# Will this change to a Trainium2 kernel pass its check?

The kernel runs 3 model parts in a row (stable3, qwenmoe, mobilellm) on the 8 cores of one Trainium2 chip. It is written with Tile and Bass and kept as a source tree under src/, which a build step joins into one file. The check builds it, runs it in the instruction-level simulator with the race detector on, and compares the outputs with a reference. The source before the change passes.

## The change

~~~diff
--- a/src/common/arena.py
+++ b/src/common/arena.py
@@ -14,7 +14,7 @@
     "ss_row": ([1, 48], F32), "ss_all": ([8, 48], F32), "h4a": ([128, 8, 48], BF16), "h4b": ([128, 48], BF16), "rdiag": ([48, 48], F32),
     "r4": ([128, 48], F32), "gate4": ([128, 144], F32), "up4": ([128, 144], F32), "silu4": ([128, 144], F32), "hid4": ([128, 3, 48], BF16),
     "part4": ([48, 1152], BF16), "got4": ([48, 8, 144], BF16), "y2": ([48, 144], BF16), "out2": ([48, 1152], BF16),
-    "got1": ([96, 2048], BF16), "ht2": ([128, 8, 192], BF16), "gotf": ([48, 8, 144], BF16), "gq": ([48, 1922], BF16),
+    "probe": ([128, 2], BF16), "probe_all": ([128, 8, 2], BF16), "got1": ([96, 2048], BF16), "ht2": ([128, 8, 192], BF16), "gotf": ([48, 8, 144], BF16), "gq": ([48, 1922], BF16),
     "out0": ([96, 2560], BF16), "out1": ([96, 2048], BF16),
 }
 ZONES = {
--- a/src/common/exchange.py
+++ b/src/common/exchange.py
@@ -3,6 +3,7 @@
 from concourse.replica_groups import get_cc_xor_peer_info
 from src.common.kit import CORES, F32
 LANDINGS = {
+    "probe": ("probe_all",),
     "y0 parts": ("got1",), "h2": ("ht2",), "y0 rows": ("out0",), "y1 parts": ("gotf",), "qkv parts": ("gq",), "mix": ("mt_all",),
     "h4": ("h4a", "h4b", "ss_all"), "mlp parts": ("got4",), "row parts": ("got_a", "got_o"), "y2 rows": ("out2",), "rest rows": ("out0", "out1"),
 }
@@ -18,11 +19,16 @@
     def __exit__(self, *what):
         return self.opened.__exit__(*what)
     def at(self, name):
+        self.name = name
         self.came, self.tensors = self.sem[name], [self.mem[t] for t in LANDINGS[name]]
         return self
     def broadcast(self, dst, src, **pattern):
         return self.cc.remote_dma_broadcast_einops(dst, src, remote_sem=self.came, **pattern)
     def expect(self, count):
+        if self.name in ("probe", "y0 parts", "h2", "y1 parts"):
+            for i in range(8):
+                self.cc.wait_inc(self.came, count // 8, block_collective=True, acquire=[t[:] for t in self.tensors])
+            return
         self.cc.wait_inc(self.came, count, acquire=[t[:] for t in self.tensors])
     def rows_to_owners(self, *pairs):
         n = 0
--- a/src/schedule.py
+++ b/src/schedule.py
@@ -26,11 +26,13 @@
     with mem.stack, tc.manual_schedule(engines={EngineType.Pool, EngineType.SP}), Exchange(kit) as x:
         kit.stream = Stream(kit, loads(ins))
         consts.embed(kit)
+        kit.nc.gpsimd.memset(mem["probe"][:], 0.0)
+        x.at("probe").slots_to_all(mem["probe_all"], mem["probe"])
         first_layer(kit, mem, x)
         second_layer(kit, mem, x)
         third_layer(kit, mem, x)
 def first_layer(kit, mem, x):
-    stable3.run(kit, "qw_gate11")
+    stable3.run(kit, "qw_up11")
     x.at("y0 parts").rows_to_owners((mem["got1"], mem["part1"]))
 def second_layer(kit, mem, x):
     vectors.spread(kit)
~~~

## Review

The diff changes the arena, the expect method of Exchange and the start of the schedule. The hunk in src/common/exchange.py comes first. Which counts do the callers hand to expect, how does slots_to_all send, and which semaphore does each name in LANDINGS receive?

~~~text
$ cat -n src/common/exchange.py | sed -n '1,70p'
1	import concourse.bass as bass
2	from concourse.engine_type import EngineType
3	from concourse.replica_groups import get_cc_xor_peer_info
4	from src.common.kit import CORES, F32
5	LANDINGS = {
6	    "y0 parts": ("got1",), "h2": ("ht2",), "y0 rows": ("out0",), "y1 parts": ("gotf",), "qkv parts": ("gq",), "mix": ("mt_all",),
7	    "h4": ("h4a", "h4b", "ss_all"), "mlp parts": ("got4",), "row parts": ("got_a", "got_o"), "y2 rows": ("out2",), "rest rows": ("out0", "out1"),
8	}
9	class Exchange:
10	    def __init__(self, kit):
11	        self.kit, self.mem = kit, kit.mem
12	        names = dict.fromkeys(t for ts in LANDINGS.values() for t in ts)
13	        self.opened = kit.tc.collective(replica_groups=[list(range(CORES))], shared_outs=[kit.mem[t][:] for t in names], sems=len(LANDINGS))
14	    def __enter__(self):
15	        self.cc = self.opened.__enter__()
16	        self.sem = dict(zip(LANDINGS, self.cc.sems))
17	        return self
18	    def __exit__(self, *what):
19	        return self.opened.__exit__(*what)
20	    def at(self, name):
21	        self.came, self.tensors = self.sem[name], [self.mem[t] for t in LANDINGS[name]]
22	        return self
23	    def broadcast(self, dst, src, **pattern):
24	        return self.cc.remote_dma_broadcast_einops(dst, src, remote_sem=self.came, **pattern)
25	    def expect(self, count):
26	        self.cc.wait_inc(self.came, count, acquire=[t[:] for t in self.tensors])
27	    def rows_to_owners(self, *pairs):
28	        n = 0
29	        for dst, src in pairs:
30	            for half in range(2):
31	                rows = slice(48 * half, 48 * half + 48)
32	                n += self.broadcast(dst[rows, :], src[rows, :], rearrange="R (S t) n -> S (R t) n", sizes={"t": 6})
33	        self.expect(n)
34	    def features_to_owners(self, dst, src, width):
35	        self.expect(self.broadcast(dst[:], src[0:48, :], rearrange="R q (S n) -> S q R n", sizes={"n": width}))
36	    def sequences_to_owners(self, dst, src):
37	        self.expect(self.broadcast(dst[:].bitcast(F32), src[:].bitcast(F32), rearrange="R (S t) n -> S (R t) n", sizes={"t": 6}))
38	    def slots_to_all(self, dst, src):
39	        flat = src[:] if len(src.shape) == 2 else src[:].rearrange("p k t -> p (k t)")
40	        self.expect(self.broadcast(dst[:], flat, repeat="R p f -> S p R f"))
41	    def mine_to_all(self, slots, stack, pay, row, rows):
42	        n = self.broadcast(slots[:], pay[:, 0, :], repeat="R p f -> S p R f")
43	        n += self.broadcast(stack[:], pay[:16, 1, :], repeat="R q f -> S (R q) f")
44	        n += self.broadcast(rows[:], row[:], repeat="R o f -> S (R o) f")
45	        self.expect(n)
46	    def to_rank0(self, pieces):
47	        for arm in self.kit.tc.SwitchCoreId([EngineType.Pool], n=128):
48	            rank = arm.logical % CORES
49	            peer = get_cc_xor_peer_info(arm.logical, rank, node_id_4=arm.node_id_4)
50	            to = {"rid": peer.peer_routing_id, "pnc": peer.peer_pid, "write_sem": self.came.sem}
51	            moves = [([bass.Src(src)], [bass.Dst(place(rank), **to)]) for place, src in pieces]
52	            self.cc.remote_dma_fused([bass.RemoteDMATransfer(pieces=moves, dma_engine_mask=peer.peer_dma_mask)])
53	            if rank == 0:
54	                come = [get_cc_xor_peer_info(arm.logical + r, r, node_id_4=arm.node_id_4).peer_dma_mask for r in range(CORES)]
55	                self.expect(sum(bin(m).count("1") for m in come))
56	def row_pieces(out, src, blocks, width, first=0):
57	    def place(half, n):
58	        return lambda r: out[48 * half + 6 * r:48 * half + 6 * r + 6, first + width * n:first + width * n + width]
59	    return [(place(half, n), src[32 * n + 6 * half:32 * n + 6 * half + 6, 0:width]) for n in range(blocks) for half in range(2)]
~~~

Each name takes one semaphore by position (line 16), sems equals len(LANDINGS) (line 13), and counts come from broadcast, in to_rank0 from the peers' DMA masks (lines 54 and 55). Hazards named: a split wait acquiring tiles eight times or early, a block_collective order that blocks, a remainder lost by count // 8, a semaphore limit, and probe bytes. Where does the library define wait_inc and block_collective, both taken from the diff?

~~~text
$ grep -rnE 'block_collective|def wait_inc|def remote_dma_broadcast_einops|def collective\(' lib/concourse
(library or docs, not printed)
~~~

The grep pointed to lib/concourse/tile.py, lines 607 to 806, for wait_inc and its block_collective argument. The question is whether each of several split waits executes on Pool, and what order it holds towards later sends.

~~~text
$ cat -n lib/concourse/tile.py | sed -n '727,806p'
(library or docs, not printed)
~~~

Lines 746 to 749 and 771 to 773 of lib/concourse/tile.py say that a wait with block_collective=True executes on Pool and holds this collective's later sends, and that the group deadlocks if one of those sends belongs to the awaited set or if a peer's share of the counted increments depends on one of them. The arena hunk adds probe and probe_all outside the visible ZONES: how does src/common/arena.py place those bytes and who shares them?

~~~text
$ cat -n src/common/arena.py | sed -n '1,80p'
1	from contextlib import ExitStack
2	from src.common.consts import WIDTH
3	from src.common.kit import BF16, F32
4	FIXED = {
5	    "tab32": ([128, WIDTH], F32), "tab16": ([128, WIDTH], BF16), "place": ([128, 4, 96], BF16), "minus_half": ([128, 12], F32),
6	    "stat": ([128, 64], F32), "x_all": ([96, 2560], BF16), "vec_in": ([10, 512], BF16), "rows": ([4, 864], BF16), "gates_in": ([96, 3], BF16), "vec1f": ([128, 2, 20], F32),
7	    "hid1": ([128, 7, 96], BF16), "y0": ([128, 512], BF16), "gain2": ([128, 512], BF16), "gates": ([128, 3, 96], F32),
8	    "hid2": ([128, 12, 96], BF16), "part_a": ([96, 1152], BF16), "part_o": ([96, 1408], BF16),
9	    "got_a": ([96, 1152], BF16), "got_o": ([96, 1408], BF16), "y1a": ([96, 384], BF16), "y1b": ([64, 448], BF16), "y0r": ([32, 512], BF16),
10	    "xt": ([128, 2, 48], BF16), "xg": ([128, 2, 48], BF16), "sq3": ([128, 2, 48], F32), "ga": ([128, 2], F32), "turn": ([128, 128], BF16),
11	    "gm": ([128, 2], F32), "qk": ([128, 384], BF16), "v_new": ([32, 384], BF16), "qt": ([128, 3, 4, 6], BF16),
12	    "p": ([108, 193], F32), "pb": ([108, 193], BF16), "pt": ([96, 2, 108], BF16), "dg": ([108, 108], BF16), "pn": ([6, 108], BF16),
13	    "mt": ([128, 9, 6], BF16), "mt_all": ([128, 8, 54], BF16), "x2": ([128, 2, 48], F32), "sq4": ([128, 2, 48], F32), "pay": ([128, 2, 48], BF16),
14	    "ss_row": ([1, 48], F32), "ss_all": ([8, 48], F32), "h4a": ([128, 8, 48], BF16), "h4b": ([128, 48], BF16), "rdiag": ([48, 48], F32),
15	    "r4": ([128, 48], F32), "gate4": ([128, 144], F32), "up4": ([128, 144], F32), "silu4": ([128, 144], F32), "hid4": ([128, 3, 48], BF16),
16	    "part4": ([48, 1152], BF16), "got4": ([48, 8, 144], BF16), "y2": ([48, 144], BF16), "out2": ([48, 1152], BF16),
17	    "got1": ([96, 2048], BF16), "ht2": ([128, 8, 192], BF16), "gotf": ([48, 8, 144], BF16), "gq": ([48, 1922], BF16),
18	    "out0": ([96, 2560], BF16), "out1": ([96, 2048], BF16),
19	}
20	ZONES = {
21	    "low": {
22	        "z1": (0, [96, 2560], BF16), "ht1": (5120, [128, 20, 96], BF16), "silu1": (8960, [128, 672], F32), "part1": (11648, [96, 2048], BF16),
23	        "kt": (0, [128, 18, 194], BF16), "sparse": (7008, [128, 18 * 134], BF16), "pq": (11840, [48, 1922], BF16), 
24	    },
25	    "high": {
26	        "h2": (0, [128, 512], BF16), "h2t": (1024, [128, 16, 12], BF16), "turn_parts": (1408, [128, 2, 128], F32), "sq2": (2432, [128, 512], F32),
27	        "place32": (4480, [128, 4, 96], F32),
28	        "silu2": (0, [128, 2, 288], F32), "tmp2": (2304, [128, 288], F32),
29	    },
30	}
31	RING = 112 * 1024
32	def size_of(shape, dtype):
33	    n = 4 if dtype == F32 else 2
34	    for d in shape[1:]:
35	        n *= d
36	    return -(-n // 32) * 32
37	class Arena:
38	    def __init__(self, nc):
39	        self.nc, self.stack, self.t = nc, ExitStack(), {}
40	        self.start = -(-nc.sbuf_base // 32) * 32
41	        at = 0
42	        for name, (shape, dtype) in FIXED.items():
43	            self.put(name, shape, dtype, at)
44	            at += size_of(shape, dtype)
45	        for uses in ZONES.values():
46	            for name, (offset, shape, dtype) in uses.items():
47	                self.put(name, shape, dtype, at + offset)
48	            at += max(offset + size_of(shape, dtype) for offset, shape, dtype in uses.values())
49	        self.ring_at = at
50	        self.total = at + RING
51	        self.fence = self.stack.enter_context(nc.sbuf_tensor("arena", [128, self.total // 2], BF16))
52	        self.bank = [self.stack.enter_context(nc.psum_tensor(f"bank{i}", [128, 512], F32)) for i in range(8)]
53	    def put(self, name, shape, dtype, at):
54	        self.t[name] = self.nc.alloc_sbuf_tensor_at(name, shape, dtype, offset=self.start + at)
55	        return self.t[name]
56	    def __getitem__(self, name):
57	        return self.t[name]
~~~

The schedule hunk puts the probe exchange ahead of first_layer and changes the argument of stable3.run from qw_gate11 to qw_up11. Which calls surround the hunk, in which order, and which names do later runs of the stream take?

~~~text
$ cat -n src/schedule.py | sed -n '1,80p'
1	from concourse.engine_type import EngineType
2	from src.common import consts, outputs, vectors
3	from src.common.arena import Arena
4	from src.common.exchange import Exchange, row_pieces
5	from src.common.kit import Kit
6	from src.common.lines import Line
7	from src.common.stream import Stream
8	from src.mobilellm import attend, finish, keys, mlp, out, project
9	from src.mobilellm import config as mobilellm_config
10	from src.mobilellm.config import MINE
11	from src.qwenmoe import config as qwenmoe_config
12	from src.qwenmoe import head
13	from src.qwenmoe import layer as qwenmoe
14	from src.stable3 import config as stable3_config
15	from src.stable3 import layer as stable3
16	from src.stable3 import rest as stable3_rest
17	def loads(ins):
18	    b = qwenmoe_config.loads_down(ins, "b", qwenmoe_config.B)
19	    return (stable3_config.loads(ins) + qwenmoe_config.loads_in(ins) + qwenmoe_config.loads_down(ins, "a", qwenmoe_config.A)
20	            + mobilellm_config.loads_project(ins) + mobilellm_config.loads_past(ins, "k") + mobilellm_config.loads_past(ins, "v")
21	            + b[:2] + mobilellm_config.loads_out(ins) + b[2:] + mobilellm_config.loads_mlp(ins) + stable3_rest.loads(ins))
22	def run(tc, ins, outs):
23	    kit = Kit(tc, ins, outs)
24	    mem = kit.mem = Arena(kit.nc)
25	    kit.lines = {name: Line(tc, name) for name in ("xin", "tab", "vin", "small", "place", "pe", "act", "dve", "pool")}
26	    with mem.stack, tc.manual_schedule(engines={EngineType.Pool, EngineType.SP}), Exchange(kit) as x:
27	        kit.stream = Stream(kit, loads(ins))
28	        consts.embed(kit)
29	        first_layer(kit, mem, x)
30	        second_layer(kit, mem, x)
31	        third_layer(kit, mem, x)
32	def first_layer(kit, mem, x):
33	    stable3.run(kit, "qw_gate11")
34	    x.at("y0 parts").rows_to_owners((mem["got1"], mem["part1"]))
35	def second_layer(kit, mem, x):
36	    vectors.spread(kit)
37	    head.run(kit)
38	    x.at("h2").slots_to_all(mem["ht2"], mem["h2t"])
39	    qwenmoe.run(kit, "mo_k")
40	    x.at("y1 parts").features_to_owners(mem["gotf"], mem["part_a"], MINE)
41	def third_layer(kit, mem, x):
42	    nc, outs = kit.nc, kit.outs
43	    project.run(kit, "qw_down_b1")
44	    x.at("qkv parts").sequences_to_owners(mem["gq"], mem["pq"])
45	    x.at("y0 rows").to_rank0(row_pieces(mem["out0"], mem["y0"], 4, 512))
46	    keys.run(kit)
47	    attend.run(kit, "mo_up")
48	    x.at("mix").slots_to_all(mem["mt_all"], mem["mt"])
49	    qwenmoe.rest_begin(kit)
50	    out.run(kit, "mo_down")
51	    x.at("h4").mine_to_all(mem["h4a"], mem["h4b"], mem["pay"], mem["ss_row"], mem["ss_all"])
52	    qwenmoe.rest_end(kit)
53	    mlp.run(kit, "st_rest")
54	    x.at("mlp parts").features_to_owners(mem["got4"], mem["part4"], MINE)
55	    stable3_rest.run(kit)
56	    x.at("row parts").rows_to_owners((mem["got_a"], mem["part_a"]), (mem["got_o"], mem["part_o"]))
57	    finish.run(kit)
58	    x.at("y2 rows").to_rank0([(lambda r: mem["out2"][:, MINE * r:MINE * r + MINE], mem["y2"][:])])
59	    nc.sync.dma_start(out=outs[2][:, :], in_=mem["out2"][:])
60	    outputs.rows(kit)
61	    x.at("rest rows").to_rank0(row_pieces(mem["out1"], mem["y1a"], 3, 384) + row_pieces(mem["out1"], mem["y1b"], 2, 448, 1152)
62	                               + row_pieces(mem["out0"], mem["y0r"], 1, 512, 2048))
63	    nc.sync.dma_start(out=outs[0][:, :], in_=mem["out0"][:])
64	    nc.sync.dma_start(out=outs[1][:, :], in_=mem["out1"][:])
~~~

Line 26 of src/schedule.py passes Pool and SP to tc.manual_schedule; arena lines 42 to 50 lay FIXED end to end, so probe and probe_all overlap no other tile placed there, while total grows before RING. For stable3.run's argument and the ring: how does src/common/stream.py, imported on line 7, issue loads up to a name, and on which queue does it wait?

~~~text
$ cat -n src/common/stream.py | sed -n '1,80p'
1	from dataclasses import dataclass, field
2	from src.common.arena import RING, size_of
3	from src.common.kit import BF16
4	from src.common.lines import Line
5	SEMS = 16
6	@dataclass
7	class Load:
8	    name: str
9	    shape: list
10	    pieces: object
11	    tensor: object = None
12	    ready: int = 0
13	    line: object = None
14	    after: int = -1
15	    dmas: list = field(default_factory=list)
16	class Stream:
17	    def __init__(self, kit, loads):
18	        self.kit, self.loads, self.issued, self.released = kit, loads, 0, 0
19	        self.by_name = {ld.name: ld for ld in loads}
20	        self.lines = [Line(kit.tc, f"load{i}") for i in range(SEMS)]
21	        for line in self.lines:
22	            kit.lines[line.name] = line
23	        self.freed = kit.lines["freed"] = Line(kit.tc, "freed")
24	        self.plan()
25	    def plan(self):
26	        at, spans, counts = 0, [], [0] * SEMS
27	        for i, ld in enumerate(self.loads):
28	            n = size_of(ld.shape, BF16)
29	            if at + n > RING:
30	                at = 0
31	            ld.tensor = self.kit.mem.put(f"w{i}", ld.shape, BF16, self.kit.mem.ring_at + at)
32	            over = [k for k, (a, b) in enumerate(spans) if a < at + n and at < b]
33	            ld.after = max([i - SEMS] + over)
34	            spans.append((at, at + n))
35	            at += n
36	            ld.line, ld.dmas = self.lines[i % SEMS], ld.pieces(ld.tensor)
37	            counts[i % SEMS] += 16 * len(ld.dmas)
38	            ld.ready = counts[i % SEMS]
39	        for i in range(1, len(self.loads)):
40	            self.loads[i].after = max(self.loads[i].after, self.loads[i - 1].after)
41	    def issue(self, upto, hold=None):
42	        sync = self.kit.nc.sync
43	        if hold:
44	            hold[0].wait(sync, hold[1])
45	        last = self.loads.index(self.by_name[upto])
46	        while self.issued <= last:
47	            ld = self.loads[self.issued]
48	            if ld.after >= 0:
49	                self.freed.wait(sync, ld.after + 1)
50	            for dst, src in ld.dmas:
51	                count = ld.line.inc(sync.dma_start(out=dst, in_=src), 16)
52	            assert count == ld.ready
53	            self.issued += 1
54	    def wait(self, engine, name):
55	        ld = self.by_name[name]
56	        ld.line.wait(engine, ld.ready)
57	        return ld.tensor
58	    def free(self, inst, name):
59	        assert self.loads[self.released].name == name, (name, self.loads[self.released].name)
60	        self.released += 1
61	        self.freed.inc(inst)
62	    def count_of(self, name):
63	        return self.loads.index(self.by_name[name]) + 1
64	    def begin(self):
65	        self.first = self.released, self.issued
66	    def ends(self, sec):
67	        for i in range(self.first[0], self.released):
68	            sec.ends(self.freed, i + 1, self.loads[i].tensor)
69	        for ld in self.loads[max(self.released, self.first[1]):self.issued]:
70	            sec.ends(ld.line, ld.ready, ld.tensor)
~~~

Lines 41 to 53 of src/common/stream.py make SP issue every load up to the name and, where ld.after is 0 or more, first wait for freed of ld.after plus 1. Which loads does src/stable3 put in the list, what shapes do they have, and where does its run issue and free them?

~~~text
$ grep -rnE 'Load\(|\.issue\(|\.free\(|\.begin\(|\.ends\(|qw_|def loads|def run|critical|KB|TILES|^[A-Z_]+ *=' src/stable3
src/stable3/down.py:21:            stream.free(mm, load)
src/stable3/config.py:4:TILES = CHUNKS * J
src/stable3/config.py:5:HID = [128] * 6 + [96]
src/stable3/config.py:7:FLIP = (4, 5, 6, 7)
src/stable3/config.py:8:VEC = 0
src/stable3/config.py:9:DOWN = (4, 5, 6, 7)
src/stable3/config.py:10:MAIN = 2048
src/stable3/config.py:11:PER_LOAD = 2
src/stable3/config.py:12:def loads(ins):
src/stable3/config.py:17:            out.append(Load(f"st_{name}{c}", [128, J * F], lambda t, w=w: [(t[:], w)]))
src/stable3/config.py:21:        out.append(Load(f"st_down{d}", [128, PER_LOAD, MAIN], lambda t, src=src: [(t[:], src)]))
src/stable3/config.py:22:    out.append(Load("st_down3", [96, 1, MAIN], lambda t: [(t[:, 0, :], wd[768:864, 0:MAIN])]))
src/stable3/layer.py:5:def run(kit, upto):
src/stable3/layer.py:15:        kit.stream.issue("st_down3")
src/stable3/layer.py:19:            sec.ends(pool, pool.inc(nc.gpsimd.memset(mem[name][:], 0.0)), mem[name])
src/stable3/layer.py:27:        kit.stream.issue(upto)
src/stable3/layer.py:30:                sec.ends(line, line.total, mem[name])
src/stable3/layer.py:32:                sec.ends(line, line.total, mem.bank[b])
src/stable3/layer.py:34:            sec.ends(lines["small"], lines["small"].total, mem[name])
src/stable3/layer.py:35:        sec.ends(lines["place"], 16, mem["place32"])
src/stable3/rest.py:4:BANK = 3
src/stable3/rest.py:5:def loads(ins):
src/stable3/rest.py:8:    return [Load("st_rest", [128, 7, 512], lambda t: [(t[:, 0:6, :], src), (t[:96, 6, :], wd[768:864, MAIN:])])]
src/stable3/rest.py:9:def run(kit):
src/stable3/rest.py:18:        stream.free(mm, "st_rest")
src/stable3/rest.py:22:            sec.ends(dve, done, mem[name])
src/stable3/rest.py:23:        sec.ends(dve, done, mem.bank[BANK])
src/stable3/gate_up.py:2:from src.stable3.config import CHUNKS, GATE, HID, J, TILES, UP
src/stable3/gate_up.py:21:                                      start=k == 0 and m % 4 == 0, stop=k == TILES - 1, skip_group_check=True)
src/stable3/gate_up.py:23:                    stream.free(mm, load)
~~~

The ring order in src/schedule.py line 19 puts the loads of stable3_config before those of qwenmoe_config. Which names and frees does src/qwenmoe set?

~~~text
$ grep -rnE 'Load\(|\.issue\(|\.free\(|\.begin\(|\.ends\(|qw_|def loads|def run|critical|^[A-Z_, ]+ *=|for .* in |return' src/qwenmoe
src/qwenmoe/down.py:4:    for i, (first, width) in enumerate(cols):
src/qwenmoe/down.py:10:    return out
src/qwenmoe/down.py:14:    for i, at, n, src, width in pieces(cols):
src/qwenmoe/down.py:21:    for e in experts:
src/qwenmoe/down.py:22:        load = f"qw_down_{part}{e}"
src/qwenmoe/down.py:27:        order = [(m, i) for i in range(len(cols)) for m in range(3)] if last else [(m, i) for m in range(3) for i in range(len(cols))]
src/qwenmoe/down.py:28:        for m, i in order:
src/qwenmoe/down.py:34:        stream.free(mm, load)
src/qwenmoe/down.py:35:    return done
src/qwenmoe/down.py:40:    for i, (first, width) in enumerate(cols):
src/qwenmoe/down.py:45:            kit.lines["freed"].wait(eng, kit.stream.count_of(f"qw_down_{part}3"))
src/qwenmoe/down.py:48:    return counts
src/qwenmoe/experts.py:7:    for name, bank in (("gate", GATE[e % 2]), ("up", UP[e % 2])):
src/qwenmoe/experts.py:8:        for line, count in free:
src/qwenmoe/experts.py:10:        for h in range(HALVES):
src/qwenmoe/experts.py:11:            load = f"qw_{name}{e}{h}"
src/qwenmoe/experts.py:13:            for c in (2 * h, 2 * h + 1):
src/qwenmoe/experts.py:14:                for j in range(J):
src/qwenmoe/experts.py:15:                    for m, rows in enumerate(HID):
src/qwenmoe/experts.py:21:            stream.free(mm, load)
src/qwenmoe/experts.py:23:    return began
src/qwenmoe/experts.py:30:    freed.wait(nc.scalar, kit.stream.count_of(f"qw_gate{e}1"))
src/qwenmoe/experts.py:32:    for rows, a, b in parts:
src/qwenmoe/experts.py:37:    freed.wait(nc.vector, kit.stream.count_of(f"qw_up{e}1"))
src/qwenmoe/experts.py:39:    for rows, a, b in parts:
src/qwenmoe/experts.py:44:        return silu, read, read
src/qwenmoe/experts.py:46:    for rows, a, b in parts:
src/qwenmoe/experts.py:51:    return silu, read, dve.inc(last)
src/qwenmoe/config.py:2:D, F = 2048, 352
src/qwenmoe/config.py:3:EXPERTS = 4
src/qwenmoe/config.py:4:J = 4
src/qwenmoe/config.py:5:TILES = 16
src/qwenmoe/config.py:6:HID = [128, 128, 96]
src/qwenmoe/config.py:7:GATE, UP = (0, 2), (1, 3)
src/qwenmoe/config.py:8:HALVES = 2
src/qwenmoe/config.py:9:A = [(0, 384), (384, 384), (768, 384)]
src/qwenmoe/config.py:10:B = [(1152, 448), (1600, 448)]
src/qwenmoe/config.py:11:DOWN_A, DOWN_B = (4, 5, 6), (5, 6)
src/qwenmoe/config.py:13:    return ins[f"qwenmoe_w_{name}"][e] if e < 3 else ins[f"qwenmoe_w_s{name[0]}"]
src/qwenmoe/config.py:14:def loads_in(ins):
(85 lines in all)
~~~

The src/stable3 listing holds issue calls (layer.py lines 15 and 27), frees and load shapes, though not the values of J and F, and the cut output for src/qwenmoe holds no Load line, so the ring remains open. The eight waits of count // 8 on one semaphore weigh more: in docs, what is said of a wait that different increments can meet, or of a partial count on a collective semaphore?

~~~text
$ grep -rnE '[Ss]emaphore.{0,60}race|race.{0,60}semaphore|partial (count|wait|arrival)|different increments|which increments|any of the increments|part of (the|a) (set|arrivals)|wait_inc' docs
(library or docs, not printed)
~~~

The docs grep pointed to 02-tile.md lines 120, 324, 328 and 329, on wait_inc and critical sections, and to no rule on partial counts; that question remains open. What do the files under lib/concourse say of a collective wait that some of the increments can meet, and of remote_wait_inc?

~~~text
$ grep -rnE '[Ss]emaphore race|def remote_wait_inc|SemaphoreRace|race on sem|can (also )?(meet|satisfy) |different (increments|senders|subsets?)|partial (count|sum|set)|some of (the|its) (increments|arrivals|sends)|unordered increments|ambiguous' lib/concourse
(library or docs, not printed)
~~~

The grep pointed to lib/concourse/race_detector.pyi line 42, where SemaphoreRace is a class, and to bass_core_rust.pyi line 350 for remote_wait_inc; the first grep of lib/concourse had pointed to line 284 for the broadcast. Neither showed the rule for partial counts. What conditions does race_detector.pyi give around line 42 for a semaphore wait that differing increments can meet?

~~~text
$ cat -n lib/concourse/race_detector.pyi | sed -n '1,80p'
(library or docs, not printed)
~~~

Line 42 of race_detector.pyi only declares SemaphoreRace, so its condition is not shown. The two greps of lib/concourse pointed to bass_core_rust.pyi lines 284 and 350, which hold the broadcast and remote_wait_inc. What value does the broadcast return, and what is said of counts below the whole set?

~~~text
$ cat -n lib/concourse/bass_core_rust.pyi | sed -n '284,363p'
(library or docs, not printed)
~~~

Lines 284 to 360 of bass_core_rust.pyi give signatures and no rule on the returned count or partial waits, so that question stays open. Memory is closed for tile overlap by arena lines 42 to 50, not for total capacity. Of the ring, stream.py was read, but not the size of every load. The heaviest hazard is the eight partial waits on one semaphore. Does the check report a race there?

## Verdict

1. The change adds probe and probe_all, a probe exchange before first_layer, a longer prefetch up to qw_up11, and eight executing waits of count // 8 for four names.
2. Before, src/common/exchange.py line 26 made one marker for the whole count. By lib/concourse/tile.py lines 739 to 749 the default marker on one of the block's own semaphores executes nothing itself; later accesses on this core to the tiles named in acquire= wait for the arrivals. With block_collective the wait executes on Pool.
3. Memory: arena.py lines 42 to 50 lay FIXED end to end, so the new tiles overlap no other arena tile. Total capacity was not read and stays open.
4. Semaphore sharing: exchange.py lines 13 and 16 size sems by LANDINGS and pair each name with its own semaphore. The library's limit on sems was not read and stays open.
5. Blocking: rows_to_owners, features_to_owners and slots_to_all (lines 27 to 40) broadcast before expect, so a core's own sends precede its waits. A cycle is unlikely, though Pool work in other files stays open.
6. Ring: stream.py lines 41 to 53 wait for freed before a load whose ld.after is 0 or more. The load sizes for qw_up11 were not read; open, likely harmless.
7. Remainder: divisibility of count by 8 was not shown; open.
8. The weightiest risk: the cores send into one semaphore with no shown mutual order, so a wait for an early eighth can likely be met by different senders' increments. Likely the detector reports that as a semaphore race.

Forecast: semaphore race.

## The check

~~~text
tile_stack_stable3_qwenmoe_mobilellm.py: 29 modules, 1282 lines
E   concourse.bass_interp.WorkerRaceCondition: Worker process crashed during simulation: 1 (exit code 1), 3 (exit code 1), 5 (exit code 1), 6 (exit code 1), 7 (exit code 1), 8 (exit code 1)
E   Worker 1 raised bass_rust.SemaphoreRace: core 7 (I-223) increments semaphore 110:collective_0_88 from 2 to 4 and is ordered neither after Pool (I-228)'s wait for it >= 2 nor after core 0 (I-223) (incremented it to 2), which that wait counted: on hardware it may land first and be what that wait saw instead.
E   (The other workers' errors are in this exception's `raised`, and on stderr.)
1 failed
~~~

## Finding the cause

The output shows a SemaphoreRace: Pool's I-228 waits for semaphore 110 at 2, and core 7 may be seen in place of core 0. It does not name the exchange behind the semaphore. Which workers' errors and source lines does check.log print for collective_0_88?

~~~text
$ grep -rnE 'SemaphoreRace|collective_0_88|src/.*exchange|schedule.py|I-228' check.log
31:bass_rust.SemaphoreRace: core 7 (I-223) increments semaphore 110:collective_0_88 from 2 to 4 and is ordered neither after Pool (I-228)'s wait for it >= 2 nor after core 0 (I-223) (incremented it to 2), which that wait counted: on hardware it may land first and be what that wait saw instead.
47:bass_rust.SemaphoreRace: core 7 (I-223) increments semaphore 110:collective_0_88 from 2 to 4 and is ordered neither after Pool (I-228)'s wait for it >= 2 nor after core 6 (I-223) (incremented it to 2), which that wait counted: on hardware it may land first and be what that wait saw instead.
63:bass_rust.SemaphoreRace: core 7 (I-223) increments semaphore 110:collective_0_88 from 2 to 4 and is ordered neither after Pool (I-228)'s wait for it >= 2 nor after core 5 (I-223) (incremented it to 2), which that wait counted: on hardware it may land first and be what that wait saw instead.
79:bass_rust.SemaphoreRace: core 7 (I-223) increments semaphore 110:collective_0_88 from 2 to 4 and is ordered neither after Pool (I-228)'s wait for it >= 2 nor after core 4 (I-223) (incremented it to 2), which that wait counted: on hardware it may land first and be what that wait saw instead.
95:bass_rust.SemaphoreRace: core 5 (I-223) increments semaphore 110:collective_0_88 from 2 to 4 and is ordered neither after Pool (I-228)'s wait for it >= 2 nor after core 7 (I-223) (incremented it to 2), which that wait counted: on hardware it may land first and be what that wait saw instead.
111:bass_rust.SemaphoreRace: core 7 (I-223) increments semaphore 110:collective_0_88 from 2 to 4 and is ordered neither after Pool (I-228)'s wait for it >= 2 nor after core 2 (I-223) (incremented it to 2), which that wait counted: on hardware it may land first and be what that wait saw instead.
126:E   Worker 1 raised bass_rust.SemaphoreRace: core 7 (I-223) increments semaphore 110:collective_0_88 from 2 to 4 and is ordered neither after Pool (I-228)'s wait for it >= 2 nor after core 0 (I-223) (incremented it to 2), which that wait counted: on hardware it may land first and be what that wait saw instead.
~~~

The six errors in check.log name the same Pool wait, I-228 at 2, with differing first senders; those lines do not name the exchange or a source line. This patch keeps the blocking wait for the four names but counts the whole set at once. Does the changed kernel pass with one wait per exchange?

The message names Pool's I-228, which waits for semaphore 110 at 2 or more, and I-223 of two cores. Core 7 takes the semaphore from 2 to 4 in this run, after core 0 took it to 2, but nothing orders core 7 after core 0 or after the wait. On hardware core 7 may land first and meet the wait. The added loop in expect in src/common/exchange.py sets this off: for the four listed names it waits for count // 8 eight times, so the first wait asks for one sender's share although any core may supply it. Before the change, one marker announced the whole count. A single executing wait for the whole count needs every sender's increments, so their order stops mattering.

~~~diff
--- a/src/common/exchange.py
+++ b/src/common/exchange.py
@@ -26,8 +26,7 @@
         return self.cc.remote_dma_broadcast_einops(dst, src, remote_sem=self.came, **pattern)
     def expect(self, count):
         if self.name in ("probe", "y0 parts", "h2", "y1 parts"):
-            for i in range(8):
-                self.cc.wait_inc(self.came, count // 8, block_collective=True, acquire=[t[:] for t in self.tensors])
+            self.cc.wait_inc(self.came, count, block_collective=True, acquire=[t[:] for t in self.tensors])
             return
         self.cc.wait_inc(self.came, count, acquire=[t[:] for t in self.tensors])
     def rows_to_owners(self, *pairs):
~~~

The check likely passes: the partial waits are gone, and a wait for the full count accepts the increments in any arrival order. The blocking wait stays on Pool, and the probe and the longer prefetch stay. A remaining stall from a later Pool wait is possible but less likely.

~~~text
tile_stack_stable3_qwenmoe_mobilellm.py: 29 modules, 1281 lines
Relative error of output 0 in the simulator: 3.066e-03
Relative error of output 1 in the simulator: 4.716e-03
Relative error of output 2 in the simulator: 6.292e-03
1 passed
~~~

## Why

In src/common/exchange.py the changed expect called wait_inc eight times with count // 8 and block_collective=True at each of four exchanges. The failing run reports a SemaphoreRace on semaphore 110, collective_0_88: on worker 1, Pool's I-228 waits for at least 2, core 0's I-223 brought it to 2, and core 7's I-223, ordered neither after that wait nor after core 0's, may land first on hardware and be what the wait saw. Replacing only that loop by one blocking wait for the whole count passed, with the probe and qw_up11 kept. The messages do not name the exchange behind semaphore 110.

In these runs, eight waits for an eighth of an exchange's count each failed where the senders' increments were unordered, while one wait_inc for the whole count held, with block_collective=True or without it.

Read before the verdict: src/common/exchange.py:1-70, lib/concourse/tile.py:727-806, src/common/arena.py:1-80, src/schedule.py:1-80, src/common/stream.py:1-80, lib/concourse/race_detector.pyi:1-80, lib/concourse/bass_core_rust.pyi:284-363.
